# Will this change to a Trainium2 kernel pass its check?

The kernel runs 3 model parts in a row (lintf, moonenc, read2) on the 8 cores of one Trainium2 chip. It is written with Tile and Bass and kept as a source tree under src/, which a build step joins into one file. The check builds it, runs it in the instruction-level simulator with the race detector on, and compares the outputs with a reference. The source before the change passes.

## The change

~~~diff
--- a/src/common/arena.py
+++ b/src/common/arena.py
@@ -44,7 +44,7 @@
     161792,
     ("m_n", [96, 416], BF), ("m_hT", [104, 4, 96], BF), ("m_hT_all", [104, 4, 768], BF),
     ("m_qk", [128, 6, 2, 52], BF), ("m_rot", [128, 8, 3, 2, 16], F32),
-    ("m_qkT", [128, 2, 768], BF), ("m_vaug", [128, 6, 53], BF), ("m_negm", [128, 6], BF), ("m_inv", [128, 6], F32),
+    ("m_qkT", [128, 2, 768], BF), ("m_vaug", [128, 6, 53], BF), ("m_negm", [128, 6], BF), ("m_inv", [128, 6], F32), ("m_max", [128, 6, 2], F32),
     ("r_gm", [128, 576], BF), ("r_go", [128, 576], BF),
 )
 MOON_LATE = rows(
--- a/src/lintf/front.py
+++ b/src/lintf/front.py
@@ -68,7 +68,7 @@
         attend.turn(e, 1)
         attend.mix(e, 2)
         attend.turn(e, 2)
-        warm.fill(e, 7, 17, last=True)
+        warm.fill(e, 7, 20, last=True)
 def run(e):
     with exchange.meet(e, [e.sb("mix_r")]) as cc:
         section(e)
--- a/src/lintf/mlp.py
+++ b/src/lintf/mlp.py
@@ -1,7 +1,6 @@
 from concourse import mybir
 from src.common import exchange, pipe, stream
 from src.lintf import config as C
-from src.read2 import table
 ACTF = mybir.ActivationFunctionType
 def up(e):
     pe, w = e.pe, e.sb("w_mup")
@@ -28,7 +27,7 @@
         eng = e.act if n else e.dve
         eng.wait_ge(e.sem("m_dn"), d + 1)
         (eng.copy(out, src) if n else eng.tensor_copy(out, src)).then_inc(e.sem(f"m_y{n}"), 1)
-def run(e, loads, n, units):
+def run(e, loads, n):
     s, sb = e.sem, e.sb
     done = {
         (s("m_up"), 4): [sb("h2T_a0")[:]],
@@ -44,8 +43,6 @@
             n = stream.feed(e, done, loads, n)
             up(e)
             down(e)
-            table.claim(e, done, *units, banks=[4, 5, 6, 7])
-            table.flips(e, *units, banks=[4, 5, 6, 7])
         for k in (0, 1):
             exchange.scatter(cc, sb(f"yr{k}")[:], sb(f"yT{k}")[:], "R p S c t -> S p R c t", slot=k)
     return n
--- a/src/lintf/project.py
+++ b/src/lintf/project.py
@@ -35,7 +35,7 @@
         last.then_inc(e.sem(f"o_hT{b}"), 1)
 def carry(e, n):
     p = e.pool
-    p.wait_ge(e.sem("o_ln"), 6)
+    p.wait_ge(e.sem("o_hn"), 1)
     p.wait_ge(e.sem(f"ring{n % stream.RING}"), 16)
     p.tensor_tensor(e.sb("xb")[:], e.sb("res")[:], e.sb("row")[:], ALU.add).then_inc(e.sem("o_xb"), 1)
 def run(e, loads, n, units):
--- a/src/moonenc/attend.py
+++ b/src/moonenc/attend.py
@@ -4,22 +4,23 @@
 from src.moonenc import config as C
 ALU, ACTF, AX = mybir.AluOpType, mybir.ActivationFunctionType, mybir.AxisListType
 def rowmax(e, j):
-    qkT, ps = e.sb("m_qkT"), e.bank(0, [128, 768])
-    q = qkT[:, 0, 128 * j : 128 * j + 128]
-    if j == 0:
-        for b in (0, 1):
+    qkT, v, s, two = e.sb("m_qkT"), e.dve, e.sem("a_max"), e.sb("m_max")[:, j, :]
+    for b in (0, 1):
+        if j == 0:
             e.pe.wait_ge(e.sem(f"a_qkT{b}"), 1)
-    else:
-        e.pe.wait_ge(e.sem("a_max"), j)
-    e.pe.matmul(ps[:, 0:512], q, qkT[:, 1, 0:512], start=True, stop=True)
-    e.pe.matmul(ps[:, 512:768], q, qkT[:, 1, 512:768], start=True, stop=True).then_inc(e.sem("a_s"), 1)
-    e.dve.wait_ge(e.sem("a_s"), j + 1)
-    e.dve.tensor_reduce(e.sb("m_negm")[:, j : j + 1], ps, AX.X, ALU.max, negate=True).then_inc(e.sem("a_max"), 1)
+        else:
+            e.pe.wait_ge(s, 3 * j - 2 + b)
+        ps = e.bank(b, [128, 384])
+        e.pe.matmul(ps, qkT[:, 0, 128 * j : 128 * j + 128], qkT[:, 1, 384 * b : 384 * b + 384], start=True, stop=True).then_inc(e.sem("a_s"), 1)
+        v.wait_ge(e.sem("a_s"), 2 * j + b + 1)
+        v.tensor_reduce(two[:, b : b + 1], ps, AX.X, ALU.max, negate=True).then_inc(s, 1)
+    v.wait_ge(s, 3 * j + 2)
+    v.tensor_tensor(e.sb("m_negm")[:, j : j + 1], two[:, 0:1], two[:, 1:2], ALU.min).then_inc(s, 1)
 def weights(e, j):
     pe, qkT, ident = e.pe, e.sb("m_qkT"), e.sb("ident")
     pair = e.bank(2 + 2 * (j % 2), [128, 6, 128])
     q, negm = qkT[:, 0, 128 * j : 128 * j + 128], e.sb("m_negm")[:, j : j + 1].to_broadcast([128, 128])
-    pe.wait_ge(e.sem("a_max"), j + 1)
+    pe.wait_ge(e.sem("a_max"), 3 * j + 3)
     if j > 1:
         pe.wait_ge(e.sem("a_p"), j - 1)
     for lo, hi in ((0, 4), (4, 6)):
--- a/src/moonenc/handover.py
+++ b/src/moonenc/handover.py
@@ -14,13 +14,14 @@
     with exchange.meet(e, [sb("m_hT_all")], stream="features") as cc:
         with e.tc.tile_critical(name="handover", done=done):
             fold.half(e, 0)
-            warm.claim(e, done, 6)
-            warm.fill(e, 6, 10, last=True)
+            warm.claim(e, done, 3, 6)
+            warm.fill(e, 6, 10)
             e.dve.wait_ge(s("f_y"), 1)
             norm.to_features(e, sb("y0")[:, 0:416], sb("m_hT")[:], sb("m_ga")[:, 0, :], 2, s("f_ln"), 0)
             fold.half(e, 1)
             evac.table(e, mybir.ActivationFunctionType.Exp).then_inc(s("f_spare"), 1)
             table.claim(e, done, *units, banks=[4, 5, 6, 7])
             table.flips(e, *units, banks=[4, 5, 6, 7])
+            warm.fill(e, 3, 6, last=True)
         layer.gather_features(cc, e)
 
--- a/src/moonenc/layer.py
+++ b/src/moonenc/layer.py
@@ -9,8 +9,8 @@
         (s("a_qkv"), 2): [sb("m_hT_all")[:], sb("mw_qkv")[:]],
         (s("a_rot"), 4): [sb("m_rot")[:], sb("m_cos")[:], sb("m_sin")[:]],
         (s("a_qk_tp"), 2): [sb("m_qk")[:]],
-        (s("a_qkT0"), 1): [], (s("a_qkT1"), 1): [], (s("a_s"), tiles): [],
-        (s("a_max"), tiles): [e.pairs[0][:]],
+        (s("a_qkT0"), 1): [], (s("a_qkT1"), 1): [], (s("a_s"), 2 * tiles): [],
+        (s("a_max"), 3 * tiles): [e.pairs[0][:], sb("m_max")[:]],
         (s("a_sT"), tiles): [sb("m_qkT")[:], sb("m_negm")[:]],
         (s("a_p"), tiles): [e.pairs[1][:], e.pairs[2][:]],
         (s("a_mix"), tiles): [sb("m_vaug")[:], *(sb(f"m_pT{k}")[:] for k in range(3))],
@@ -27,10 +27,8 @@
             for b in (0, 1):
                 qkv.project(e, b)
                 qkv.rotate(e, b)
-            warm.claim(e, done, 2, 4)
-            warm.fill(e, 4, 4)
+            warm.claim(e, done, 2)
             qkv.flip(e, 0)
-            warm.fill(e, 4, 2)
             qkv.flip(e, 1)
             attend.rowmax(e, 0)
             for j in range(tiles):
@@ -81,9 +79,10 @@
             table.flips_on_act(e, mid[0], 0, mid[1], banks=[6, 7])
             norm.to_features(e, sb("m_x")[:], sb("m_h2T")[:104], sb("m_gm")[:, layer, :], 1, s("b_ln"), 1)
             mlp.carry(e, layer)
+            warm.claim(e, done, 2)
+            warm.fill(e, 2, 4)
             mlp.up(e)
             mlp.down(e, out[:])
-            warm.claim(e, done, 2)
             if not last:
                 warm.fill(e, 2, 10)
             if not last:
--- a/src/schedule.py
+++ b/src/schedule.py
@@ -15,17 +15,17 @@
         own = nc.sync.partition_id() * 96
         nc.sync.dma_start(e.sb("x_own")[:], ins["lintf_x"][bass.ds(own, 96), :])
         n = stream.section(e, [*lintf.middle(ins), *moonenc.small(ins)], n, "load_middle")
-        n = stream.section(e, table[:4], n, "load_table")
+        n = stream.section(e, table[:2], n, "load_table")
         front.run(e)
         consts.table(e)
-        n = project.run(e, [*lintf.late(ins), *table[4:8]], n, (0, 6))
-        n = mlp.run(e, [*moonenc.up(ins, 0), *moonenc.bias(ins), *moonenc.qkv(ins, 0), *table[8:10]], n, (6, 2))
-        handover.run(e, (8, 6))
+        n = project.run(e, lintf.late(ins), n, (0, 5))
+        n = mlp.run(e, [*moonenc.up(ins, 0), *moonenc.bias(ins), *moonenc.qkv(ins, 0), *table[2:6]], n)
+        handover.run(e, (5, 7))
         consts.moon(e)
-        n = layer.attention(e, [*moonenc.out(ins, 0), *moonenc.down(ins, 0), *table[10:12], *read2.down(ins)[1:]], n, (14, 2))
-        n = layer.block(e, 0, e.sb("y0"), [*moonenc.qkv(ins, 1), *read2.gains(ins)], n, (16, 3), (19, 6), y0_all)
-        n = layer.attention(e, [*moonenc.out(ins, 1), *moonenc.up(ins, 1), *moonenc.down(ins, 1)], n, (25, 0))
-        n = layer.block(e, 1, e.sb("m_x"), [*read2.gate(ins), *read2.down(ins)[:1]], n, (25, 3), (28, 2))
+        n = layer.attention(e, [*moonenc.out(ins, 0), *moonenc.down(ins, 0), *table[6:10]], n, (12, 2))
+        n = layer.block(e, 0, e.sb("y0"), [*moonenc.qkv(ins, 1), *read2.gains(ins)], n, (14, 3), (17, 8), y0_all)
+        n = layer.attention(e, [*moonenc.out(ins, 1), *moonenc.up(ins, 1), *moonenc.down(ins, 1), *table[10:12]], n, (25, 0))
+        n = layer.block(e, 1, e.sb("m_x"), [*read2.gate(ins), *read2.down(ins)], n, (25, 3), (28, 2))
         read2_run.before(e)
         nc.sync.dma_start(outs[0][:, :], y0_all[:, :])
         nc.sync.dma_start(outs[1][:, :].rearrange("(r p) f -> p r f", p=96), e.sb("y1_all")[:])
~~~

## Review

The diff moves table slices between sections in src/schedule.py and gives new unit ranges to table.claim and table.flips. Starting from the name table in the src/lintf/mlp.py hunk: which table pieces does a unit read, and what does claim or flips wait on before reading them?

~~~text
$ cat -n src/read2/table.py | sed -n '1,75p'
1	from src.common import pipe
2	from src.common.arena import BF
3	UNITS = 30
4	def _unit(e, q, bank):
5	    g, u = divmod(q, 5)
6	    if u < 4:
7	        k, c = 2 * g + u // 2, 2 * (u % 2)
8	        ps = e.bank(bank, [128, 2, 512], BF)
9	        blocks = [(ps[:, n, 128 * b : 128 * b + 128], e.sb(f"tab{k}")[:, b, 128 * (c + n) : 128 * (c + n) + 128]) for n in (0, 1) for b in range(4)]
10	        return blocks, [(e.sb(f"tabT{k}")[:, c : c + 2, :], ps)]
11	    ps = e.bank(bank, [64, 2, 512], BF)
12	    blocks = [(ps[:, n, 128 * b : 128 * b + 128], e.sb(f"tab{2 * g + n}")[:, b, 512:576]) for n in (0, 1) for b in range(4)]
13	    return blocks, [(e.sb(f"tabT{2 * g + n}")[0:64, 4, :], ps[:, n, :]) for n in (0, 1)]
14	def claim(e, done, first, count, banks, act_only=False):
15	    s = e.sem
16	    pieces = sorted({2 * (q // 5) + n for q in range(first, first + count) for n in ((q % 5) // 2,) * (q % 5 < 4) + (0, 1) * (q % 5 == 4)})
17	    kept = [*(e.pairs[p][:] for p in sorted({k // 2 for k in banks})), *(e.sb(f"tabT{k}")[:] for k in pieces)]
18	    if act_only:
19	        done[(s("u_ps"), count)] = [e.sb("ident")[:], *(e.sb(f"tab{k}")[:] for k in pieces)]
20	        done[(s("u_ev"), count)] = kept
21	    else:
22	        done[(s("t_ps"), count)] = [e.sb("ident")[:], *(e.sb(f"tab{k}")[:] for k in pieces)]
23	        for b in (0, 1):
24	            done[(s(f"t_ev{b}"), (count + 1 - b) // 2)] = kept
25	def flips(e, first, count, banks):
26	    s, ring = e.sem, len(banks)
27	    for k in range(count):
28	        blocks, moves = _unit(e, first + k, banks[k % ring])
29	        if k >= ring:
30	            e.pe.wait_ge(s(f"t_ev{k % 2}"), (k - ring) // 2 + 1)
31	        pipe.transposes(e.pe, blocks, e.sb("ident")[:]).then_inc(s("t_ps"), 1)
32	        eng = e.act if k % 2 else e.dve
33	        eng.wait_ge(s("t_ps"), k + 1)
34	        for out, src in moves:
35	            last = eng.copy(out, src) if k % 2 else eng.tensor_copy(out, src)
36	        last.then_inc(s(f"t_ev{k % 2}"), 1)
37	def flips_on_act(e, first, start, count, banks):
38	    s, ring = e.sem, len(banks)
39	    for k in range(start, start + count):
40	        blocks, moves = _unit(e, first + k, banks[k % ring])
41	        if k >= ring:
42	            e.pe.wait_ge(s("u_ev"), k - ring + 1)
43	        pipe.transposes(e.pe, blocks, e.sb("ident")[:]).then_inc(s("u_ps"), 1)
44	        e.act.wait_ge(s("u_ps"), k + 1)
45	        for out, src in moves:
46	            last = e.act.copy(out, src)
47	        last.then_inc(s("u_ev"), 1)
~~~

The lines show that a unit q reads tab pieces of group q//5 and that the code of flips waits on no load semaphore. Hazard A: units (5,7), (12,2), (14,3), (17,8) against table[2:6], [6:10], [10:12]. From the stream.section call in the src/schedule.py hunk: how are loads issued, counted on the ring, and declared complete?

~~~text
$ cat -n src/common/stream.py | sed -n '1,60p'
1	RING = 16
2	def feed(e, done, loads, first, queue=None):
3	    for k, (name, src, *view) in enumerate(loads, first):
4	        sem, dst = e.sem(f"ring{k % RING}"), e.sb(name)
5	        assert (sem, 16) not in done, f"{name}: more than {RING} loads in a section"
6	        done[(sem, 16)] = [dst[:]]
7	        (queue or e.sp).dma_start(view[0](dst) if view else dst[:], src).then_inc(sem, 16)
8	    return first + len(loads)
9	def section(e, loads, first, label, queue=None):
10	    done = {}
11	    with e.tc.tile_critical(name=label, done=done):
12	        return feed(e, done, loads, first, queue)
~~~

The lines answer it: each load adds 16 to ring{k % 16}, done holds its tile until that count, and more than 16 loads in one section trip an assert. Hazard B: that limit. Hazard C: the Pool wait moved from o_ln 6 to o_hn 1 in carry, from the diff. In src/lintf/project.py, what writes res, row and xb, what increments o_hn, and on which ring index does carry wait?

~~~text
$ cat -n src/lintf/project.py | sed -n '1,75p'
1	from concourse import mybir
2	from src.common import evac, exchange, norms, pipe, stream, warm
3	from src.common.arena import BF
4	from src.lintf import config as C
5	from src.read2 import table
6	ALU, ACTF = mybir.AluOpType, mybir.ActivationFunctionType
7	def prepare(e):
8	    e.pool.tensor_tensor(e.sb("xb")[:], e.sb("x_own")[:], e.sb("row")[:], ALU.add).then_inc(e.sem("in_xb"), 1)
9	def project(e):
10	    v, res, xb, st = e.dve, e.sb("res"), e.sb("xb"), e.sb("o_st")
11	    for n in (0, 1):
12	        cols, ps = slice(512 * n, 512 * n + 512), e.bank(n, [96, 512])
13	        pipe.accumulate(e.pe, ps, [(e.sb("mix_r")[:, r, :], e.sb("w_o")[:, r, cols]) for r in range(8)], None if n else e.sem("o_go")).then_inc(e.sem("o_ps"), 1)
14	        v.wait_ge(e.sem("o_ps"), n + 1)
15	        v.tensor_tensor(res[:, cols], ps, xb[:, cols], ALU.add).then_inc(e.sem("o_ln"), 1)
16	        v.wait_ge(e.sem("o_ln"), n + 1)
17	        last = v.bn_stats(st[:, n, :], res[:, cols])
18	    last.then_inc(e.sem("o_ln"), 1)
19	    v.wait_ge(e.sem("o_ln"), 3)
20	    v.bn_aggr(e.sb("o_mv")[:], st[:]).then_inc(e.sem("o_ln"), 1)
21	def norm(e):
22	    p, v, mv, vec, h2T = e.pool, e.dve, e.sb("o_mv")[:], e.sb("vec2"), e.sb("h2T")
23	    p.wait_ge(e.sem("o_ln"), 4)
24	    norms.rstd(p, mv, C.EPS, e.sb("power")[:], e.sem("o_ln"), 4)
25	    v.wait_ge(e.sem("o_ln"), 6)
26	    norms.normalize(v, e.sb("h2n")[:], e.sb("res")[:], mv).then_inc(e.sem("o_hn"), 1)
27	    e.pe.wait_ge(e.sem("o_hn"), 1)
28	    for b, eng, fn in ((0, v, evac.affine_v), (1, e.act, evac.affine_a)):
29	        ps = e.bank(2 + b, [128, 4, 96], BF)
30	        pipe.transposes(e.pe, [(ps[:, c, :], e.sb("h2n")[:, 4 * b + c :: 8]) for c in range(4)], e.sb("ident")[:]).then_inc(e.sem("o_tp"), 1)
31	        eng.wait_ge(e.sem("o_tp"), b + 1)
32	        for c in range(4):
33	            k = 4 * b + c
34	            last = fn(eng, h2T[:, :, k, :], ps[:, c, :].rearrange("p (n t) -> p n t", n=2), vec[:, C.GM + k : C.GM + k + 1], vec[:, C.BM + k : C.BM + k + 1])
35	        last.then_inc(e.sem(f"o_hT{b}"), 1)
36	def carry(e, n):
37	    p = e.pool
38	    p.wait_ge(e.sem("o_ln"), 6)
39	    p.wait_ge(e.sem(f"ring{n % stream.RING}"), 16)
40	    p.tensor_tensor(e.sb("xb")[:], e.sb("res")[:], e.sb("row")[:], ALU.add).then_inc(e.sem("o_xb"), 1)
41	def run(e, loads, n, units):
42	    s, sb = e.sem, e.sb
43	    done = {
44	        (s("o_ps"), 2): [sb("mix_r")[:], sb("w_o")[:]],
45	        (s("o_ln"), 6): [sb("o_st")[:], e.pairs[0][:]],
46	        (s("o_hn"), 1): [sb("o_mv")[:]],
47	        (s("o_tp"), 2): [sb("h2n")[:]],
48	        (s("o_hT0"), 1): [sb("h2T")[:], e.pairs[1][:], sb("vec2")[:]],
49	        (s("o_hT1"), 1): [sb("h2T")[:], e.pairs[1][:], sb("vec2")[:]],
50	        (s("o_xb"), 1): [sb("xb")[:], sb("row")[:], sb("res")[:]],
51	        (s("o_go"), 1): [],
52	        (s("o_spare"), 1): [sb("spare")[:], sb("power")[:]],
53	    }
54	    with exchange.meet(e, [sb("h2T_a0"), sb("h2T_a1")], sems=2) as cc:
55	        with e.tc.tile_critical(name="lintf_project", done=done):
56	            e.sp.wait_ge(s("o_go"), 1)
57	            last = stream.feed(e, done, loads, n)
58	            project(e)
59	            warm.fill(e, 4, 14)
60	            norm(e)
61	            carry(e, n)
62	            evac.table(e, ACTF.Gelu_apprx_tanh).then_inc(s("o_spare"), 1)
63	            table.claim(e, done, *units, banks=[4, 5, 6, 7])
64	            table.flips(e, *units, banks=[4, 5, 6, 7])
65	            warm.claim(e, done, 0, 4)
66	            warm.fill(e, 0, 16, last=True)
67	        for k in (0, 1):
68	            exchange.gather(cc, sb(f"h2T_a{k}")[:], sb("h2T")[:, k], "R p c t -> S p R c t", slot=k)
69	    return last
~~~

In these lines o_hn gains one increment, on line 26, after DVE has met o_ln 6; carry waits ring{n}, the first load of its section, and units (0,5) stay inside pieces 0 and 1. Hazard D: table.claim was removed from src/lintf/mlp.py, though it declared banks 4 to 7. Which banks do up and down use there, and does done still list them all?

~~~text
$ cat -n src/lintf/mlp.py | sed -n '1,55p'
1	from concourse import mybir
2	from src.common import exchange, pipe, stream
3	from src.lintf import config as C
4	from src.read2 import table
5	ACTF = mybir.ActivationFunctionType
6	def up(e):
7	    pe, w = e.pe, e.sb("w_mup")
8	    for u in range(8):
9	        n, m = divmod(u, 4)
10	        ps, hT = e.bank(4 + u % 4, [128, 8, 48]), e.sb(f"h2T_a{n}")
11	        if u > 3:
12	            pe.wait_ge(e.sem("m_gelu"), u - 3)
13	        pipe.accumulate(pe, ps, [(w[:, c, m::4], hT[:, :, c, :]) for c in range(C.KC)]).then_inc(e.sem("m_up"), 1)
14	        e.act.wait_ge(e.sem("m_up"), u + 1)
15	        out = e.sb("hidT")[:, m, C.HALF * n : C.HALF * n + C.HALF].rearrange("p (r t) -> p r t", r=8)
16	        e.act.activation(out, ps, ACTF.Gelu_apprx_tanh, bias=e.sb("vec2")[:, C.BUP + m : C.BUP + m + 1]).then_inc(e.sem("m_gelu"), 1)
17	def down(e):
18	    pe, hid, w = e.pe, e.sb("hidT"), e.sb("w_mdown")
19	    for d in range(16):
20	        c, n = divmod(d, 2)
21	        ps = e.bank(d % 4, [128, 384])
22	        pe.wait_ge(e.sem("m_gelu"), 4 * n + 4)
23	        if c > 1:
24	            pe.wait_ge(e.sem(f"m_y{n}"), c - 1)
25	        half = slice(C.HALF * n, C.HALF * n + C.HALF)
26	        pipe.accumulate(pe, ps, [(w[:, m, 128 * c : 128 * c + 128], hid[:, m, half]) for m in range(C.MC)]).then_inc(e.sem("m_dn"), 1)
27	        out, src = e.sb(f"yT{c // 4}")[:, :, c % 4, 48 * n : 48 * n + 48], ps.rearrange("p (s t) -> p s t", s=8)
28	        eng = e.act if n else e.dve
29	        eng.wait_ge(e.sem("m_dn"), d + 1)
30	        (eng.copy(out, src) if n else eng.tensor_copy(out, src)).then_inc(e.sem(f"m_y{n}"), 1)
31	def run(e, loads, n, units):
32	    s, sb = e.sem, e.sb
33	    done = {
34	        (s("m_up"), 4): [sb("h2T_a0")[:]],
35	        (s("m_up"), 8): [sb("h2T_a1")[:], sb("w_mup")[:]],
36	        (s("m_gelu"), 8): [sb("vec2")[:], e.pairs[2][:], e.pairs[3][:]],
37	        (s("m_y0"), 4): [sb("yT0")[:]], (s("m_y1"), 4): [sb("yT0")[:]],
38	        (s("m_dn"), 16): [sb("hidT")[:], sb("w_mdown")[:]],
39	        (s("m_y0"), 8): [sb("yT1")[:], e.pairs[0][:], e.pairs[1][:]], (s("m_y1"), 8): [sb("yT1")[:], e.pairs[0][:], e.pairs[1][:]],
40	    }
41	    with exchange.meet(e, [sb("yr0"), sb("yr1")], sems=2) as cc:
42	        with e.tc.tile_critical(name="lintf_mlp", done=done):
43	            e.sp.wait_ge(s("m_up"), 1)
44	            n = stream.feed(e, done, loads, n)
45	            up(e)
46	            down(e)
47	            table.claim(e, done, *units, banks=[4, 5, 6, 7])
48	            table.flips(e, *units, banks=[4, 5, 6, 7])
49	        for k in (0, 1):
50	            exchange.scatter(cc, sb(f"yr{k}")[:], sb(f"yT{k}")[:], "R p S c t -> S p R c t", slot=k)
51	    return n
~~~

These lines close hazard D: up uses banks 4 to 7, released by m_gelu 8, and down uses banks 0 to 3, released by m_y0 and m_y1 at 8. Hazard E: m_max moves r_gm and r_go, and tab pieces now load and live later. From the src/common/arena.py hunk: which offsets and lifetimes do those tiles share with others?

~~~text
$ cat -n src/common/arena.py | sed -n '1,80p'
1	from concourse import mybir
2	BF, F32 = mybir.dt.bfloat16, mybir.dt.float32
3	SIZE = 212480
4	def rows(at, *specs):
5	    out = {}
6	    for name, shape, dtype in specs:
7	        n = 2 if dtype is BF else 4
8	        for d in shape[1:]:
9	            n *= d
10	        out[name] = (at, shape, dtype)
11	        at += n + 31 & ~31
12	    out["end"] = (at, None, None)
13	    return out
14	LINTF_FRONT = rows(
15	    55296,
16	    *((f"x{g}", [128, 2, 1024], BF) for g in range(3)),
17	    *((f"hn{i}", [128, 1024], BF) for i in range(6)),
18	    ("hT", [128, 8, 768], BF),
19	    ("wq", [128, 8, 128], BF), ("wk", [128, 8, 128], BF), ("wv", [128, 8, 128], BF),
20	    ("qz", [128, 2, 768], BF), ("kT", [128, 768], BF), ("vaug", [128, 6, 2, 65], BF),
21	    ("elu0", [128, 2, 256], F32), ("elu1", [128, 2, 256], F32),
22	    ("mixn", [128, 6, 128], BF), ("mixT", [128, 768], BF),
23	    ("in_st", [128, 6, 2, 6], F32), ("in_mv", [128, 6, 2], F32), ("den", [128, 4], F32),
24	)
25	LINTF_SCORES = rows(LINTF_FRONT["hn0"][0], *((f"sT{g}{h}", [128, 1408], BF) for g in range(2) for h in range(2)))
26	LINTF_MID = rows(
27	    116736,
28	    ("w_o", [128, 8, 1024], BF),
29	    ("w_mup", [128, 8, 512], BF), ("w_mdown", [128, 4, 1024], BF),
30	    ("h2T_a0", [128, 8, 8, 48], BF), ("h2T_a1", [128, 8, 8, 48], BF), ("hidT", [128, 4, 768], BF),
31	    ("yT0", [128, 8, 4, 96], BF), ("yT1", [128, 8, 4, 96], BF),
32	    ("yr0", [128, 8, 4, 96], BF), ("yr1", [128, 8, 4, 96], BF),
33	    ("mix_r", [128, 8, 96], BF),
34	    ("x_own", [96, 1024], BF), ("row", [96, 1024], BF), ("xb", [96, 1024], F32), ("res", [96, 1024], F32),
35	    ("h2n", [96, 1024], BF), ("h2T", [128, 2, 8, 48], BF),
36	)
37	LINTF_OUT = rows(LINTF_MID["h2n"][0], ("y0", [96, 1024], BF))
38	MOON_W = {
39	    **rows(116736, ("mw_up", [128, 4, 1664], BF), ("m_bdown", [96, 2, 416], BF), ("mw_qkv", [104, 4, 3, 52], BF)),
40	    **rows(133120, ("mw_o", [52, 8, 416], BF)),
41	    **rows(149504, ("mw_down", [128, 13, 416], BF)),
42	}
43	MOON = rows(
44	    161792,
45	    ("m_n", [96, 416], BF), ("m_hT", [104, 4, 96], BF), ("m_hT_all", [104, 4, 768], BF),
46	    ("m_qk", [128, 6, 2, 52], BF), ("m_rot", [128, 8, 3, 2, 16], F32),
47	    ("m_qkT", [128, 2, 768], BF), ("m_vaug", [128, 6, 53], BF), ("m_negm", [128, 6], BF), ("m_inv", [128, 6], F32),
48	    ("r_gm", [128, 576], BF), ("r_go", [128, 576], BF),
49	)
50	MOON_LATE = rows(
51	    180224,
52	    *((f"m_pT{k}", [128, 768], BF) for k in range(3)),
53	    ("m_mixn", [128, 6, 52], BF), ("m_mixT", [52, 768], BF), ("m_mix_r", [52, 8, 96], BF),
54	    ("m_hid", [128, 13, 96], BF), ("m_h2T", [128, 4, 96], BF),
55	)
56	MOON_X = rows(192512, ("m_x", [96, 416], F32), ("m_xb", [96, 416], F32))
57	MOON_OUT = rows(161792 + 832 + 768, ("y1_all", [96, 8, 416], BF), ("m_y", [96, 416], BF))
58	TABLE = {
59	    **rows(0, *((f"tab{k}", [128, 4, 576], BF) for k in range(12))),
60	    **rows(55296, *((f"tabT{k}", [128, 5, 512], BF) for k in range(12))),
61	}
62	READ_W = {
63	    **rows(139776, ("r_wd1", [96, 8, 576], BF)),
64	    **rows(196096, ("r_wd0", [96, 8, 576], BF), ("r_gu", [96, 6, 2, 192], BF)),
65	}
66	READ = {
67	    **rows(
68	        170880,
69	        ("r_x", [128, 576], BF), ("r_h", [128, 576], BF), ("r_hT6", [96, 6, 128], BF), ("r_a", [128, 192], F32),
70	        ("r_hid", [128, 192], BF), ("r_hidT", [96, 2, 128], BF), ("r_ss", [128, 2], F32),
71	    ),
72	    **rows(
73	        116736,
74	        *((f"r_p{k}", [128, 1024], BF) for k in range(2)), *((f"r_pT{k}", [128, 8, 128], BF) for k in range(2)),
75	        ("r_acc", [128, 576], F32), ("r_h2", [128, 576], BF), ("r_hT", [128, 5, 128], BF),
76	    ),
77	    **rows(149504, ("r_o", [128, 8, 576], BF), ("r_send", [128, 576], BF)),
78	    **rows(
79	        180224,
80	        ("r_hidT_all", [96, 8, 2, 128], BF), *((f"r_dg{k}", [128, 128], BF) for k in range(8)), ("r_out", [128, 576], BF),
~~~

Hazard E is closed for m_max: from 161792 the padded rows put it at 177632, and r_go ends at 180000, below 180224; tab pieces end at 55296, where LINTF_FRONT starts. Hazard F: warm.claim and warm.fill moved, with bank 2 now filled before mlp.up. From the hunks of src/moonenc/layer.py: who uses bank 2 there, and do claims and unit ranges stay in order?

~~~text
$ cat -n src/moonenc/layer.py | sed -n '20,99p'
20	        (s("a_mixT0"), 1): [sb("m_mixT")[:], e.pairs[3][:]], (s("a_mixT1"), 1): [sb("m_mixT")[:], e.pairs[3][:]],
21	        (s("a_spare"), 1): [sb("spare")[:], sb("power")[:]],
22	    }
23	    with exchange.meet(e, [sb("m_mix_r")]) as cc:
24	        with e.tc.tile_critical(name="moon_attend", done=done):
25	            e.sp.wait_ge(s("a_qkv"), 2)
26	            n = stream.feed(e, done, loads, n)
27	            for b in (0, 1):
28	                qkv.project(e, b)
29	                qkv.rotate(e, b)
30	            warm.claim(e, done, 2, 4)
31	            warm.fill(e, 4, 4)
32	            qkv.flip(e, 0)
33	            warm.fill(e, 4, 2)
34	            qkv.flip(e, 1)
35	            attend.rowmax(e, 0)
36	            for j in range(tiles):
37	                if j + 1 < tiles:
38	                    attend.rowmax(e, j + 1)
39	                attend.weights(e, j)
40	                if j == 5:
41	                    attend.divide(e, 0)
42	                if j > 0:
43	                    attend.mix(e, j - 1)
44	            attend.turn(e, 0)
45	            attend.mix(e, 5)
46	            attend.divide(e, 1)
47	            warm.fill(e, 2, 3)
48	            attend.turn(e, 1)
49	            evac.table(e, ACTF.Gelu_apprx_tanh).then_inc(s("a_spare"), 1)
50	            if units[1]:
51	                table.claim(e, done, *units, banks=[0, 1])
52	                table.flips(e, *units, banks=[0, 1])
53	            warm.fill(e, 2, 8, last=True)
54	        exchange.scatter(cc, sb("m_mix_r")[:], sb("m_mixT")[:], "R p (S t) -> S p R t", block=True)
55	    return n
56	def block(e, layer, x, loads, n, mid, units, y0_all=None):
57	    s, sb, last = e.sem, e.sb, layer == C.LAYERS - 1
58	    out = sb("m_y") if last else sb("m_x")
59	    got = sb("y1_all") if last else sb("m_hT_all")
60	    chain = 8 if last else 15
61	    done = {
62	        (s("b_o"), 1): [sb("m_mix_r")[:], sb("mw_o")[:]],
63	        (s("b_ln"), chain): [x[:], sb("m_st")[:], sb("m_mv")[:], sb("m_n")[:], sb("m_gm")[:], e.pairs[0][:]],
64	        (s("b_xb"), 1): [sb("m_bdown")[:]],
65	        (s("b_up"), 3): [sb("mw_up")[:], sb("m_h2T")[:]],
66	        (s("b_hid"), 3): [e.pairs[1][:], e.pairs[2][:]],
67	        (s("b_dn"), 1): [sb("m_hid")[:], sb("mw_down")[:]],
68	        (s("b_y"), 1): [sb("m_xb")[:], sb("m_x")[:], out[:], e.pairs[2][:]],
69	    }
70	    done[(s("b_spare"), 1)] = [sb("spare")[:], sb("power")[:]]
71	    if not last:
72	        done[(s("b_ln"), chain)] += [sb("m_x")[:], sb("m_ga")[:], sb("m_hT")[:]]
73	    with exchange.meet(e, [got] if y0_all is None else [got, y0_all], sems=2) as cc:
74	        if y0_all is not None:
75	            exchange.gather(cc, y0_all[:, :], sb("y0")[:], "R p c -> S (R p) c", slot=1)
76	        with e.tc.tile_critical(name="moon_block", done=done):
77	            e.sp.wait_ge(s("b_o"), 1)
78	            n = stream.feed(e, done, loads, n)
79	            mlp.project(e, x[:, 0:416])
80	            table.claim(e, done, *mid, banks=[6, 7], act_only=True)
81	            table.flips_on_act(e, mid[0], 0, mid[1], banks=[6, 7])
82	            norm.to_features(e, sb("m_x")[:], sb("m_h2T")[:104], sb("m_gm")[:, layer, :], 1, s("b_ln"), 1)
83	            mlp.carry(e, layer)
84	            mlp.up(e)
85	            mlp.down(e, out[:])
86	            warm.claim(e, done, 2)
87	            if not last:
88	                warm.fill(e, 2, 10)
89	            if not last:
90	                norm.to_features(e, sb("m_x")[:], sb("m_hT")[:], sb("m_ga")[:, layer + 1, :], 1, s("b_ln"), 8)
91	            evac.table(e, ACTF.Exp).then_inc(s("b_spare"), 1)
92	            if units[1]:
93	                table.claim(e, done, *units, banks=[6, 7])
94	                table.flips(e, *units, banks=[6, 7])
95	            warm.fill(e, 2, 34 if last else 12, last=True)
96	        if last:
97	            exchange.gather(cc, got[:], out[:], "R p f -> S p R f")
98	        else:
99	            gather_features(cc, e)
~~~

The block lines show done listing pairs[1] and pairs[2] at b_hid 3, and pairs[2] again at b_y 1, and in the diff both unit ranges of block 0 come after the sections that load their pieces; bank 2's users inside mlp.up they do not show. From hazard B and ring in src/common/stream.py: who waits on ring, how do claim and fill in warm work, and how long are the load lists passed to src/schedule.py?

~~~text
$ grep -rnE 'ring\{|\.RING|o_hn|"a_max"|"a_s"|warm\.(claim|fill)|def (claim|fill|small|middle|late|up|out|down|qkv|bias|gains|gate|table)\(|^ +return \[|w_s|p_warm' src
src/common/warm.py:1:def fill(e, bank, n, last=False):
src/common/warm.py:7:def claim(e, done, *banks):
src/common/arena.py:101:    return [nc.alloc_psum_tensor(f"pair{k}", [128, 2, 512], F32) for k in range(4)]
src/common/stream.py:4:        sem, dst = e.sem(f"ring{k % RING}"), e.sb(name)
src/common/evac.py:7:def table(e, func):
src/common/consts.py:20:def table(e):
src/common/sems.py:8:    "dve0": "in_ln o_hn f_y a_rot b_y d_y s_m e_dg",
src/moonenc/handover.py:17:            warm.claim(e, done, 6)
src/moonenc/handover.py:18:            warm.fill(e, 6, 10, last=True)
src/moonenc/layer.py:12:        (s("a_qkT0"), 1): [], (s("a_qkT1"), 1): [], (s("a_s"), tiles): [],
src/moonenc/layer.py:13:        (s("a_max"), tiles): [e.pairs[0][:]],
src/moonenc/layer.py:30:            warm.claim(e, done, 2, 4)
src/moonenc/layer.py:31:            warm.fill(e, 4, 4)
src/moonenc/layer.py:33:            warm.fill(e, 4, 2)
src/moonenc/layer.py:47:            warm.fill(e, 2, 3)
src/moonenc/layer.py:53:            warm.fill(e, 2, 8, last=True)
src/moonenc/layer.py:86:            warm.claim(e, done, 2)
src/moonenc/layer.py:88:                warm.fill(e, 2, 10)
src/moonenc/layer.py:95:            warm.fill(e, 2, 34 if last else 12, last=True)
src/moonenc/mlp.py:14:def up(e):
src/moonenc/mlp.py:24:def down(e, out):
src/moonenc/plan.py:3:def small(ins):
src/moonenc/plan.py:5:    return [
src/moonenc/plan.py:9:def qkv(ins, layer):
src/moonenc/plan.py:10:    return [("mw_qkv", ins[f"moonenc_w_{n}"][layer].rearrange("(p c) e -> p c e", c=4), lambda t, k=k: t[:, :, k, :]) for k, n in enumerate("qkv")]
src/moonenc/plan.py:11:def out(ins, layer):
src/moonenc/plan.py:12:    return [("mw_o", ins["moonenc_w_o"][layer].rearrange("(r p) n -> p r n", p=52))]
src/moonenc/plan.py:13:def up(ins, layer):
src/moonenc/plan.py:14:    return [
src/moonenc/plan.py:18:def down(ins, layer):
src/moonenc/plan.py:19:    return [("mw_down", ins["moonenc_w_down"][layer].rearrange("(p m) n -> p m n", m=13))]
src/moonenc/plan.py:20:def bias(ins):
src/moonenc/plan.py:21:    return [("m_bdown", ins["moonenc_b_down"][:, :].unsqueeze(0).to_broadcast([96, 2, 416]))]
src/moonenc/attend.py:13:        e.pe.wait_ge(e.sem("a_max"), j)
src/moonenc/attend.py:15:    e.pe.matmul(ps[:, 512:768], q, qkT[:, 1, 512:768], start=True, stop=True).then_inc(e.sem("a_s"), 1)
src/moonenc/attend.py:16:    e.dve.wait_ge(e.sem("a_s"), j + 1)
src/moonenc/attend.py:17:    e.dve.tensor_reduce(e.sb("m_negm")[:, j : j + 1], ps, AX.X, ALU.max, negate=True).then_inc(e.sem("a_max"), 1)
src/moonenc/attend.py:22:    pe.wait_ge(e.sem("a_max"), j + 1)
src/read2/down.py:34:        warm.claim(e, done, 4)
src/read2/down.py:35:        warm.fill(e, 4, 14)
(74 lines in all)
~~~

The results show warm's two functions at src/common/warm.py:1 and 7 and shared semaphore rows in src/common/sems.py:8, but not the ring waits past the cut, nor full load counts. Hazard G: rowmax b=0 now starts after a_qkT0 alone. In the qkv, mlp and fold sources, which bank and part of m_qkT does each flip cover, and what uses bank 2?

~~~text
$ grep -rnE 'e\.bank\(|m_qkT|a_qkT|a_qk_tp|wait_ge|range\(3\)|divmod|def |then_inc\(e\.sem\("b_' src/moonenc
src/moonenc/handover.py:6:def run(e, units):
src/moonenc/handover.py:19:            e.dve.wait_ge(s("f_y"), 1)
src/moonenc/norm.py:6:def to_features(e, x, out, gain, bank, sem, n):
src/moonenc/norm.py:9:    e.pool.wait_ge(sem, n + 2)
src/moonenc/norm.py:11:    v.wait_ge(sem, n + 4)
src/moonenc/norm.py:13:    ps = e.bank(bank, [104, 4, 96], BF)
src/moonenc/norm.py:14:    e.pe.wait_ge(sem, n + 5)
src/moonenc/norm.py:16:    v.wait_ge(sem, n + 6)
src/moonenc/layer.py:6:def attention(e, loads, n, units):
src/moonenc/layer.py:11:        (s("a_qk_tp"), 2): [sb("m_qk")[:]],
src/moonenc/layer.py:12:        (s("a_qkT0"), 1): [], (s("a_qkT1"), 1): [], (s("a_s"), tiles): [],
src/moonenc/layer.py:14:        (s("a_sT"), tiles): [sb("m_qkT")[:], sb("m_negm")[:]],
src/moonenc/layer.py:16:        (s("a_mix"), tiles): [sb("m_vaug")[:], *(sb(f"m_pT{k}")[:] for k in range(3))],
src/moonenc/layer.py:25:            e.sp.wait_ge(s("a_qkv"), 2)
src/moonenc/layer.py:56:def block(e, layer, x, loads, n, mid, units, y0_all=None):
src/moonenc/layer.py:77:            e.sp.wait_ge(s("b_o"), 1)
src/moonenc/layer.py:101:def gather_features(cc, e):
src/moonenc/mlp.py:5:def project(e, x):
src/moonenc/mlp.py:6:    ps = e.bank(0, [96, 416])
src/moonenc/mlp.py:7:    pipe.accumulate(e.pe, ps, [(e.sb("m_mix_r")[:, r, :], e.sb("mw_o")[:, r, :]) for r in range(8)]).then_inc(e.sem("b_o"), 1)
src/moonenc/mlp.py:8:    e.dve.wait_ge(e.sem("b_o"), 1)
src/moonenc/mlp.py:9:    e.dve.tensor_tensor(e.sb("m_x")[:], ps, x, ALU.add).then_inc(e.sem("b_ln"), 1)
src/moonenc/mlp.py:10:    e.dve.wait_ge(e.sem("b_ln"), 1)
src/moonenc/mlp.py:11:def carry(e, layer):
src/moonenc/mlp.py:12:    e.pool.wait_ge(e.sem("b_ln"), 8)
src/moonenc/mlp.py:13:    e.pool.tensor_tensor(e.sb("m_xb")[:], e.sb("m_x")[:], e.sb("m_bdown")[:, layer, :], ALU.add).then_inc(e.sem("b_xb"), 1)
src/moonenc/mlp.py:14:def up(e):
src/moonenc/mlp.py:16:    e.pe.wait_ge(e.sem("b_ln"), 8)
src/moonenc/mlp.py:18:        ps = e.bank(2 + k, [128, hi - lo, 96])
src/moonenc/mlp.py:21:        last.then_inc(e.sem("b_up"), 1)
src/moonenc/mlp.py:22:        e.act.wait_ge(e.sem("b_up"), k + 1)
src/moonenc/mlp.py:23:        e.act.activation(e.sb("m_hid")[:, lo:hi, :], ps, ACTF.Gelu_apprx_tanh).then_inc(e.sem("b_hid"), 1)
src/moonenc/mlp.py:24:def down(e, out):
src/moonenc/mlp.py:25:    ps, hid, w = e.bank(5, [96, 416]), e.sb("m_hid"), e.sb("mw_down")
src/moonenc/mlp.py:28:            e.pe.wait_ge(e.sem("b_hid"), m // 5 + 1)
src/moonenc/mlp.py:30:    last.then_inc(e.sem("b_dn"), 1)
src/moonenc/mlp.py:31:    e.dve.wait_ge(e.sem("b_dn"), 1)
src/moonenc/mlp.py:32:    e.dve.wait_ge(e.sem("b_xb"), 1)
src/moonenc/mlp.py:33:    e.dve.tensor_tensor(out, ps, e.sb("m_xb")[:], ALU.add).then_inc(e.sem("b_y"), 1)
src/moonenc/mlp.py:34:    e.dve.wait_ge(e.sem("b_y"), 1)
(85 lines in all)
~~~

The cut list showed up in src/moonenc/mlp.py writing bank 2 with PE and reading it on ACT, and down waiting b_hid 3, so the early fill on bank 2 stays in PE order; qkv did not appear. Hazard G remains: from qkv.flip in src/moonenc/layer.py, which half of m_qkT and which bank belong to a_qkT0 and a_qkT1?

~~~text
$ cat -n src/moonenc/qkv.py | sed -n '1,60p'
1	from concourse import mybir
2	from src.common import pipe
3	from src.common.arena import BF
4	from src.moonenc import config as C
5	ALU = mybir.AluOpType
6	def project(e, b):
7	    ps, hT, w = e.bank(b, [128, 3, 156]), e.sb("m_hT_all"), e.sb("mw_qkv")
8	    for t in range(3):
9	        tok = slice(128 * (3 * b + t), 128 * (3 * b + t) + 128)
10	        last = pipe.accumulate(e.pe, ps[:, t, :], [(hT[:, c, tok], w[:, c].rearrange("p n e -> p (n e)")) for c in range(C.KC)])
11	    last.then_inc(e.sem("a_qkv"), 1)
12	def rotate(e, b):
13	    v, s, rot = e.dve, e.sem("a_rot"), e.sb("m_rot")[:, 4 * b : 4 * b + 4]
14	    ps = e.bank(b, [128, 3, 3, 52])
15	    x = [ps[:, :, 0:2, k : C.ROT : 2] for k in (0, 1)]
16	    tiles = slice(3 * b, 3 * b + 3)
17	    cos, sin = (e.sb(n)[:, tiles, :].unsqueeze(2).to_broadcast([128, 3, 2, 16]) for n in ("m_cos", "m_sin"))
18	    v.wait_ge(e.sem("a_qkv"), b + 1)
19	    for k, (a, t) in enumerate(((x[0], cos), (x[1], sin), (x[1], cos), (x[0], sin))):
20	        last = v.tensor_tensor(rot[:, k], a, t, ALU.mult)
21	    last.then_inc(s, 1)
22	    qk = e.sb("m_qk")[:, tiles]
23	    v.wait_ge(s, 2 * b + 1)
24	    v.tensor_tensor(qk[:, :, :, 0 : C.ROT : 2], rot[:, 0], rot[:, 1], ALU.subtract)
25	    v.tensor_tensor(qk[:, :, :, 1 : C.ROT : 2], rot[:, 2], rot[:, 3], ALU.add).then_inc(s, 1)
26	    e.act.wait_ge(s, 2 * b + 1)
27	    e.act.copy(qk[:, :, :, C.ROT :], ps[:, :, 0:2, C.ROT :])
28	    e.act.copy(e.sb("m_vaug")[:, tiles, 0 : C.E], ps[:, :, 2, :]).then_inc(e.sem("a_cp"), 1)
29	def flip(e, b):
30	    ps = e.bank(2 + b, [52, 2, 384], BF)
31	    e.pe.wait_ge(e.sem("a_rot"), 2 * b + 2)
32	    e.pe.wait_ge(e.sem("a_cp"), b + 1)
33	    blocks = [(ps[:, n, 128 * t : 128 * t + 128], e.sb("m_qk")[:, 3 * b + t, n, :]) for n in (0, 1) for t in range(3)]
34	    pipe.transposes(e.pe, blocks, e.sb("ident")[:]).then_inc(e.sem("a_qk_tp"), 1)
35	    out, eng = e.sb("m_qkT")[0:52, :, 384 * b : 384 * b + 384], e.dve if b else e.act
36	    eng.wait_ge(e.sem("a_qk_tp"), b + 1)
37	    (eng.tensor_copy(out, ps) if b else eng.copy(out, ps)).then_inc(e.sem(f"a_qkT{b}"), 1)
~~~

flip b fills columns 384b to 384b+384 of m_qkT, so rowmax 0 with b=0 needs a_qkT0 alone and b=1 gets a_qkT1; a_rot and a_cp free banks 0 and 1 earlier on PE. Hazard H: shared semaphores, since counts of a_max, a_s, t_ev and the ring index n all shift. In src/common/sems.py, seen at line 8, which names share one semaphore and when is it cleared?

~~~text
$ cat -n src/common/sems.py | sed -n '1,60p'
1	SHARED = {
2	    "pe0": "in_tp o_ps m_up f_ps a_qkv b_o d_ps s_l e_ps",
3	    "pe1": "in_qk_ps o_tp m_dn a_qk_tp b_up s_t",
4	    "pe2": "in_v_ps a_s b_dn s_o",
5	    "pe3": "in_s_ps a_sT",
6	    "pe4": "in_mix a_mix",
7	    "pe5": "in_mix_tp a_mix_tp u_ps",
8	    "dve0": "in_ln o_hn f_y a_rot b_y d_y s_m e_dg",
9	    "dve1": "in_hT_v o_hT0 m_y0 a_qkT1 s_acc e_out1",
10	    "dve5": "in_v a_mixT1",
11	    "dve2": "in_qk a_max",
12	    "dve3": "in_mixn a_mixn",
13	    "dve4": "in_hn s_sum",
14	    "act0": "in_hT_a o_hT1 m_gelu a_qkT0 b_hid s_p e_out0",
15	    "act1": "in_elu m_y1 a_p s_al",
16	    "act2": "in_mixT a_mixT0 s_pT",
17	    "act4": "a_cp u_ev",
18	    "act3": "o_spare f_spare a_spare b_spare",
19	    "pool0": "in_vec o_xb",
20	    "pool1": "in_xb b_xb",
21	    "pool2": "in_rstd",
22	    "chain0": "o_ln f_ln b_ln g_n d_n e_c",
23	    "chain1": "g_h d_t",
24	}
25	OF = {name: shared for shared, names in SHARED.items() for name in names.split()}
~~~

The rows show o_hn, a_max, a_s and u_ps sharing with names of other prefixes; t_ps is not listed, and no line shows how a count carries over from section to section. Hazard I: fold.half runs PE before warm.fill on bank 3 in src/moonenc/handover.py. Where is fold's PSUM, what does warm write and count, and how many loads do gate, gains, down and up return?

~~~text
$ grep -rnE 'f_ps|f_y|import.*fold|\bwarm"|done\[\(.*banks|range\(n\)|start=True.*last|ring\{|\("(r_wd[01]|r_gu|r_gm|r_go|mw_up)", ins|f"r_wd|tab\{k\}"|"r_wd1"' src
src/common/warm.py:3:    for _ in range(n):
src/common/warm.py:6:        product.then_inc(e.sem("warm"), 1)
src/common/warm.py:8:    done[(e.sem("warm"), 1)] = [e.sb("ident")[:], e.sb("mask3")[:], *(e.pairs[p][:] for p in sorted({k // 2 for k in banks}))]
src/common/arena.py:59:    **rows(0, *((f"tab{k}", [128, 4, 576], BF) for k in range(12))),
src/common/arena.py:63:    **rows(139776, ("r_wd1", [96, 8, 576], BF)),
src/common/stream.py:4:        sem, dst = e.sem(f"ring{k % RING}"), e.sb(name)
src/common/sems.py:2:    "pe0": "in_tp o_ps m_up f_ps a_qkv b_o d_ps s_l e_ps",
src/common/sems.py:8:    "dve0": "in_ln o_hn f_y a_rot b_y d_y s_m e_dg",
src/moonenc/handover.py:3:from src.lintf import fold
src/moonenc/handover.py:10:        (s("f_ps"), 2): [sb("yr0")[:], sb("yr1")[:]],
src/moonenc/handover.py:11:        (s("f_y"), 2): [sb("y0")[:], sb("xb")[:], e.pairs[0][:]],
src/moonenc/handover.py:19:            e.dve.wait_ge(s("f_y"), 1)
src/moonenc/plan.py:15:        ("mw_up", ins["moonenc_w_up"][layer].rearrange("(p c) n -> p c n", c=4), lambda t: t[:104]),
src/moonenc/plan.py:16:        ("mw_up", ins["moonenc_b_up"][layer : layer + 1, :], lambda t: t[104:105, 3, :]),
src/read2/down.py:9:        pairs = [(e.sb("r_hidT_all")[:, r, m, :], e.sb(f"r_wd{r // 4}")[:, (2 * r + m) % 8, cols]) for r in range(8) for m in (0, 1)]
src/read2/down.py:26:        (s("d_ps"), 2): [sb("r_hidT_all")[:], sb("r_wd0")[:], sb("r_wd1")[:]],
src/read2/readout.py:86:        (s("s_o"), n): [sb("r_pT0")[:], sb("r_pT1")[:], *(sb(f"tab{k}")[:] for k in range(12))],
src/read2/readout.py:95:        for g in range(n):
src/read2/plan.py:5:    return [(f"tab{k}", rows[:, 4 * k : 4 * k + 4, :]) for k in range(12)]
src/read2/plan.py:7:    return [("r_gu", ins[f"read2_w_{n}"][:, :].rearrange("(p c) n -> p c n", p=96), lambda t, k=k: t[:, :, k, :]) for k, n in enumerate(("gate", "up"))]
src/read2/plan.py:12:    return [("r_wd0", rows[:, 0:8, :]), ("r_wd1", rows[:, 8:16, :])]
src/read2/table.py:9:        blocks = [(ps[:, n, 128 * b : 128 * b + 128], e.sb(f"tab{k}")[:, b, 128 * (c + n) : 128 * (c + n) + 128]) for n in (0, 1) for b in range(4)]
src/read2/table.py:19:        done[(s("u_ps"), count)] = [e.sb("ident")[:], *(e.sb(f"tab{k}")[:] for k in pieces)]
src/read2/table.py:22:        done[(s("t_ps"), count)] = [e.sb("ident")[:], *(e.sb(f"tab{k}")[:] for k in pieces)]
src/lintf/project.py:39:    p.wait_ge(e.sem(f"ring{n % stream.RING}"), 16)
src/lintf/fold.py:8:    last.then_inc(e.sem("f_ps"), 1)
src/lintf/fold.py:9:    e.dve.wait_ge(e.sem("f_ps"), k + 1)
src/lintf/fold.py:11:    e.dve.tensor_tensor(e.sb("y0")[:, cols], ps, e.sb("xb")[:, cols], ALU.add).then_inc(e.sem("f_y"), 1)
~~~

The results show warm counting one increment per section with ident, mask3 and the bank pairs in done, and list lengths two for read2's gate and down and for moonenc's up; gains was not printed. Hazard I stays open: fold's PSUM bank was not printed. From src/lintf/fold.py, found at lines 8 to 11: which bank does half use, and does DVE read bank 3?

~~~text
$ cat -n src/lintf/fold.py | sed -n '1,20p'
1	from concourse import mybir
2	from src.common import pipe
3	ALU = mybir.AluOpType
4	def half(e, k):
5	    ps, yr = e.bank(k, [96, 512]), e.sb(f"yr{k}")
6	    for c in range(4):
7	        last = pipe.accumulate(e.pe, ps[:, 128 * c : 128 * c + 128], [(yr[:, r, c, :], e.sb("ident")[:]) for r in range(8)])
8	    last.then_inc(e.sem("f_ps"), 1)
9	    e.dve.wait_ge(e.sem("f_ps"), k + 1)
10	    cols = slice(512 * k, 512 * k + 512)
11	    e.dve.tensor_tensor(e.sb("y0")[:, cols], ps, e.sb("xb")[:, cols], ALU.add).then_inc(e.sem("f_y"), 1)
~~~

The lines answer the question: fold.half k uses bank k, so banks 0 and 1, and DVE reads those; bank 3 is not used by it. Hazards A to I are closed on printed lines except how ring and shared semaphores count from section to section and the length of gains, which no line showed. What does the check on the changed kernel report?

## Verdict

1. The change splits rowmax over banks 0 and 1, regroups table loads and flips, moves warm fills, and moves carry to o_hn.
2. Flips' own lines wait on no load. Units 0-4 read pieces 0-1; 5-11 read 2-4; 12-13 read 5; 14-16 read 4-6; 17-24 read 6-9; 25-29 read 10-11. Each piece loads in an earlier section, whose ring entry in done guards it.
3. carry: o_hn has one increment (project.py:26), after DVE met o_ln 6, so res and the old xb reads are covered.
4. rowmax: flip b fills columns 384b onward, so a_qkT0, then a_qkT1, suffice. PE waits 3j-2+b before reusing bank b. DVE waits 3j+2 before reading m_max, and weights waits 3j+3. Increments of a_max come from DVE in order; done counts match.
5. m_max lies at 177632; r_go ends at 180000, below 180224.
6. mlp.run without table.claim still frees pairs 2 and 3 at m_gelu 8.
7. Warm: bank 2 is filled before up writes it on the same PE; fold uses banks 0 and 1, to_features bank 2, so bank 3 is free.
8. Still open: how ring and shared semaphores count from section to section and the length of gains; both likely harmless, since n stays continuous and the load lists seen are short. The heaviest risk, rowmax's new counts, comes out ordered.

Forecast: passes.

## The check

~~~text
tile_stack_lintf_moonenc_read2.py: 38 modules, 1339 lines
Relative error of output 0 in the simulator: 3.109e-03
Relative error of output 1 in the simulator: 3.564e-03
Relative error of output 2 in the simulator: 8.972e-03
1 passed
~~~

## What the pass rests on

The check passed, with relative errors of 3.109e-03, 3.564e-03 and 8.972e-03, so the forecast held. The safety likely rests most on the a_max counts in src/moonenc/attend.py. On the lines of the changed file, does any later wait on PE cover the reuse of banks 0 and 1, or the read of m_negm, if one of those counts is lowered?

~~~text
$ cat -n src/moonenc/attend.py | sed -n '1,60p'
1	from concourse import mybir
2	from src.common import pipe
3	from src.common.arena import BF
4	from src.moonenc import config as C
5	ALU, ACTF, AX = mybir.AluOpType, mybir.ActivationFunctionType, mybir.AxisListType
6	def rowmax(e, j):
7	    qkT, v, s, two = e.sb("m_qkT"), e.dve, e.sem("a_max"), e.sb("m_max")[:, j, :]
8	    for b in (0, 1):
9	        if j == 0:
10	            e.pe.wait_ge(e.sem(f"a_qkT{b}"), 1)
11	        else:
12	            e.pe.wait_ge(s, 3 * j - 2 + b)
13	        ps = e.bank(b, [128, 384])
14	        e.pe.matmul(ps, qkT[:, 0, 128 * j : 128 * j + 128], qkT[:, 1, 384 * b : 384 * b + 384], start=True, stop=True).then_inc(e.sem("a_s"), 1)
15	        v.wait_ge(e.sem("a_s"), 2 * j + b + 1)
16	        v.tensor_reduce(two[:, b : b + 1], ps, AX.X, ALU.max, negate=True).then_inc(s, 1)
17	    v.wait_ge(s, 3 * j + 2)
18	    v.tensor_tensor(e.sb("m_negm")[:, j : j + 1], two[:, 0:1], two[:, 1:2], ALU.min).then_inc(s, 1)
19	def weights(e, j):
20	    pe, qkT, ident = e.pe, e.sb("m_qkT"), e.sb("ident")
21	    pair = e.bank(2 + 2 * (j % 2), [128, 6, 128])
22	    q, negm = qkT[:, 0, 128 * j : 128 * j + 128], e.sb("m_negm")[:, j : j + 1].to_broadcast([128, 128])
23	    pe.wait_ge(e.sem("a_max"), 3 * j + 3)
24	    if j > 1:
25	        pe.wait_ge(e.sem("a_p"), j - 1)
26	    for lo, hi in ((0, 4), (4, 6)):
27	        pe.matmul(pair[:, lo:hi, :], negm, ident[:].unsqueeze(1).to_broadcast([128, hi - lo, 128]), start=True, stop=False)
28	        for i in range(lo, hi):
29	            last = pe.matmul(pair[:, i, :], qkT[:, 1, 128 * i : 128 * i + 128], q, start=False, stop=i == hi - 1)
30	    last.then_inc(e.sem("a_sT"), 1)
31	    e.act.wait_ge(e.sem("a_sT"), j + 1)
32	    e.act.activation(e.sb(f"m_pT{j % 3}")[:].rearrange("p (i t) -> p i t", i=6), pair, ACTF.Exp, scale=C.SCALE).then_inc(e.sem("a_p"), 1)
33	BATCH = ((0, 4), (4, 6))
34	def mix(e, j):
35	    pT, ps = e.sb(f"m_pT{j % 3}"), e.bank(6 + j // 4, [128, 4, 53])
36	    e.pe.wait_ge(e.sem("a_p"), j + 1)
37	    pipe.accumulate(e.pe, ps[:, j % 4, :], [(pT[:, 128 * i : 128 * i + 128], e.sb("m_vaug")[:, i, :]) for i in range(6)]).then_inc(e.sem("a_mix"), 1)
38	def divide(e, b):
39	    v, s, (lo, hi) = e.dve, e.sem("a_mixn"), BATCH[b]
40	    ps, inv = e.bank(6 + b, [128, hi - lo, 53]), e.sb("m_inv")[:, lo:hi]
41	    v.wait_ge(e.sem("a_mix"), hi)
42	    v.reciprocal(inv, ps[:, :, 52]).then_inc(s, 1)
43	    v.wait_ge(s, 2 * b + 1)
44	    v.tensor_tensor(e.sb("m_mixn")[:, lo:hi, :], ps[:, :, 0:52], inv.unsqueeze(2).to_broadcast([128, hi - lo, 52]), ALU.mult).then_inc(s, 1)
45	def turn(e, b):
46	    lo, hi = BATCH[b]
47	    flat, rows = e.bank(6 + b, [52, hi - lo, 128], BF), e.sb("m_mixn")
48	    e.pe.wait_ge(e.sem("a_mixn"), 2 * b + 2)
49	    pipe.transposes(e.pe, [(flat[:, t - lo, :], rows[:, t, :]) for t in range(lo, hi)], e.sb("ident")[:]).then_inc(e.sem("a_mix_tp"), 1)
50	    out, src, eng = e.sb("m_mixT")[:, 128 * lo : 128 * hi], flat.rearrange("p t f -> p (t f)"), e.dve if b else e.act
51	    eng.wait_ge(e.sem("a_mix_tp"), b + 1)
52	    (eng.tensor_copy(out, src) if b else eng.copy(out, src)).then_inc(e.sem(f"a_mixT{b}"), 1)
~~~

The lines answer it: before rowmax j, PE has met at most a_max 3j-3, from weights j-2 on line 23, so nothing printed later covers line 12. The patch lowers the count of line 12 by one, but never below 1. Does the race detector then report the reuse of a bank of pair 0?

The wait on line 12 of src/moonenc/attend.py guards the reuse of banks 0 and 1. DVE adds one to a_max after reducing each half, so count 3j-2+b shows that half b of tile j-1 was read. With one less, PE may write bank b of tile j while the reduce of line 16 for tile j-1 still reads it. The wait of weights j-2 gives only 3j-3 and a_s runs from PE to DVE, so nothing else orders the two. The kernel should fail with a data race.

~~~diff
--- a/src/moonenc/attend.py
+++ b/src/moonenc/attend.py
@@ -9,7 +9,7 @@
         if j == 0:
             e.pe.wait_ge(e.sem(f"a_qkT{b}"), 1)
         else:
-            e.pe.wait_ge(s, 3 * j - 2 + b)
+            e.pe.wait_ge(s, max(1, 3 * j - 3 + b))
         ps = e.bank(b, [128, 384])
         e.pe.matmul(ps, qkT[:, 0, 128 * j : 128 * j + 128], qkT[:, 1, 384 * b : 384 * b + 384], start=True, stop=True).then_inc(e.sem("a_s"), 1)
         v.wait_ge(e.sem("a_s"), 2 * j + b + 1)
~~~

Data race: the build likely succeeds and the simulator stops with RaceCondition on the PSUM tensor pair0, between the PE matmul on line 14 and the DVE tensor_reduce on line 16 of src/moonenc/attend.py.

~~~text
tile_stack_lintf_moonenc_read2.py: 38 modules, 1339 lines
E   concourse.bass_interp.WorkerRaceCondition: Worker process crashed during simulation: 1 (exit code 1), 2 (exit code 1), 3 (exit code 1), 4 (exit code 1), 5 (exit code 1), 6 (exit code 1), 7 (exit code 1), 8 (exit code 1)
E   Worker 1 raised bass_rust.PsumBankConflict: PSUM bank conflict (core 0): DVE READ(pair0) and the earlier PE WRITE(pair0) both use PSUM bank 1, partitions 0-31, and nothing orders them: the earlier instruction is PE instruction #663 and engine DVE is only synchronized with PE instructions through #661. Two engines may not access one 2048-byte PSUM bank within the same 32-partition quadrant at the same time, reads included and whether or not their bytes overlap (here partitions 0-127 on PE and 0-127 on DVE): the bank is one single-ported RAM per partition and the hardware does not arbitrate. On trn2 the NEFF runs to completion and NRT reports TRAINIUM_NC_ERROR_TYPE_PSUM_COLLISION (NRT_EXEC_COMPLETED_WITH_ERR, code 1004), a colliding read can return corrupted data and a colliding Activation or DVE write is mostly dropped; measured for every pairing of a PE write, an Activation read or write and a DVE read or write in one block, clean across quadrants and across banks. Order the two with a semaphore wait, or put them on different banks. (neuron-cc's scheduler fences such pairs, in a 
E   Prior Instruction I-1519 :  PE Matmult wait:S[dve2]>=4 out=[dt.float32@pair0_set+512:[[1024, 128], [1, 384]]] in=[dt.bfloat16@timed_kernel/m_qkT_1402_set+1152:[[1536, 128], [1, 384]], dt.bfloat16@timed_kernel/m_qkT_1402_set+128:[[1536, 128], [1, 128]]] start_tensor_calc=True stop_tensor_calc=True tile_size=(128, 128) tile_position=(0, 0)  update:S[pe2]++1 layer=timed_kernel
E   Current Instruction I-1511 : DVE TensorReduce wait:S[pe2]>=5 out=[dt.float32@timed_kernel/m_max_1412_set+1:[[12, 128], [1, 1]]] in=[dt.float32@pair0_set+512:[[1024, 128], [1, 384]]] op=AluOpType.max axis=AxisListType.X negate=True  update:S[dve2]++1 layer=timed_kernel
E   Prior WRITE AP: PhysicalAccessPattern(ap=[[1024, 128], [1, 384]], offset=512, dtype=dt.float32, dynamic_ap_info=None, memref='pair0', memsetref='pair0_set', shape_register=None, bass_ap=None)
E   Current READ AP: PhysicalAccessPattern(ap=[[1024, 128], [1, 384]], offset=512, dtype=dt.float32, dynamic_ap_info=None, memref='pair0', memsetref='pair0_set', shape_register=None, bass_ap=None)
E   Prior Instruction Traceback:
E     File "test_sim_stack_lintf_moonenc_read2.py", line 1161, in test_tile_stack_lintf_moonenc_read2
E       _rtest()
E     File "test_sim_stack_lintf_moonenc_read2.py", line 867, in test_tile_stack_lintf_moonenc_read2
E       _ret = tile_stack_lintf_moonenc_read2_kernel(tc, ins, outs)
E     File "src/main.py:8, in tile_stack_lintf_moonenc_read2_kernel
E       schedule__run(tc, ins, outs)
E     File "src/schedule.py:25, in schedule__run
E       n = moonenc_layer__attention(e, [*moonenc_plan__out(ins, 0), *moonenc_plan__down(ins, 0), *table[6:10]], n, (12, 2))
E     File "src/moonenc/layer.py:36, in moonenc_layer__attention
E       moonenc_attend__rowmax(e, j + 1)
E     File "src/moonenc/attend.py:14, in moonenc_attend__rowmax
E       e.pe.matmul(ps, qkT[:, 0, 128 * j : 128 * j + 128], qkT[:, 1, 384 * b : 384 * b + 384], start=True, stop=True).then_inc(e.sem("a_s"), 1)
E   Current Instruction Traceback:
E     File "test_sim_stack_lintf_moonenc_read2.py", line 1161, in test_tile_stack_lintf_moonenc_read2
E       _rtest()
E     File "test_sim_stack_lintf_moonenc_read2.py", line 867, in test_tile_stack_lintf_moonenc_read2
E       _ret = tile_stack_lintf_moonenc_read2_kernel(tc, ins, outs)
E     File "src/main.py:8, in tile_stack_lintf_moonenc_read2_kernel
E       schedule__run(tc, ins, outs)
E     File "src/schedule.py:25, in schedule__run
E       n = moonenc_layer__attention(e, [*moonenc_plan__out(ins, 0), *moonenc_plan__down(ins, 0), *table[6:10]], n, (12, 2))
E     File "src/moonenc/layer.py:33, in moonenc_layer__attention
E       moonenc_attend__rowmax(e, 0)
E     File "src/moonenc/attend.py:16, in moonenc_attend__rowmax
E       v.tensor_reduce(two[:, b : b + 1], ps, moonenc_attend__AX.X, moonenc_attend__ALU.max, negate=True).then_inc(s, 1)
E   (The other workers' errors are in this exception's `raised`, and on stderr.)
1 failed
~~~

## Why

In src/moonenc/attend.py, for every tile j after the first, the line 12 wait on a_max, 3j-2+b, holds the PE matmul for half b until DVE has reduced that half of tile j-1 from the same bank of pair0. The changed kernel passed with it. With the count lowered by one, never below 1, the check failed: tile 1's matmul on line 14 and tile 0's reduce on line 16 met unordered on bank 1, reported as PsumBankConflict. The runs do not isolate the other edits, such as the regrouped table loads or carry's o_hn wait.

In these runs, rowmax after its first tile held when PE's wait counted the reduce that last read the bank being overwritten, and failed when it stopped one increment short.

Read before the verdict: src/read2/table.py:1-75, src/common/stream.py:1-60, src/lintf/project.py:1-75, src/lintf/mlp.py:1-55, src/common/arena.py:1-80, src/moonenc/layer.py:20-99, src/moonenc/qkv.py:1-60, src/common/sems.py:1-60, src/lintf/fold.py:1-20.
